# Will this change to a Trainium2 kernel pass its check?

The kernel runs 3 model parts in a row (sana, mpt1b, qwenmoe) on the 8 cores of one Trainium2 chip. It is written with Tile and Bass and kept as a source tree under src/, which a build step joins into one file. The check builds it, runs it in the instruction-level simulator with the race detector on, and compares the outputs with a reference. The source before the change passes.

## The change

~~~diff
--- a/src/mpt1b/loads.py
+++ b/src/mpt1b/loads.py
@@ -2,9 +2,11 @@
 from src.common.split import k_major
 from src.common.stream import Weights
 from src.mpt1b.config import COLS, D, KT, UP
+def flat(run):
+    return run.rearrange("p k n -> p (k n)")
 def spread(kn, layer, name, cuts=(0, 8, KT)):
     w = kn.ins[f"{layer}_w_{name}"][:, :].rearrange("(p k) n -> p k n", k=KT)
-    return Weights(kn, f"{layer}_{name}", cuts, COLS).pieces(lambda a, b, t: [(t[:], w[:, a:b, :])])
+    return Weights(kn, f"{layer}_{name}", cuts, COLS).pieces(lambda a, b, t: [(flat(t[:]), flat(w[:, a:b, :]))])
 def qkv(kn, layer="mpt1b"):
     return [piece for pieces in zip(*(spread(kn, layer, n) for n in "qkv")) for piece in pieces]
 def output(kn):
--- a/src/sana/down.py
+++ b/src/sana/down.py
@@ -9,8 +9,8 @@
     acc = project(kn, "down", kn["g0"], kn["sana_wdown"], s, [HID_P] * (HID_KT - 1) + [HID_P + 1])
     x3 = kn["x3"][:, s, :]
     kn.nc.vector.tensor_tensor(out=x3, in0=kn["res", s][:], in1=acc[:], op=ALU.add)
-    if s < 3:
-        norm.send_stats(kn, ("x3", s), x3[:, 0:256])
+def send_stats(kn, s):
+    norm.send_stats(kn, ("x3", s), kn["x3"][:, s, 0:256])
 def send_rows(kn, slots):
     parts, done = [], []
     for s in slots:
--- a/src/sana/oproj.py
+++ b/src/sana/oproj.py
@@ -17,5 +17,6 @@
     acc = project(kn, "o", kn["g0"], kn["sana_wo"], s, [P] * KT)
     x2 = kn["res", s][:]
     kn.nc.vector.tensor_tensor(out=x2, in0=x2, in1=acc[:], op=ALU.add)
-    norm.send_stats(kn, ("x2", s), x2)
+def send_stats(kn, s):
+    norm.send_stats(kn, ("x2", s), kn["res", s][:])
 
--- a/src/schedule.py
+++ b/src/schedule.py
@@ -60,37 +60,39 @@
     qs = {0: qkv.queries(kn, 0)}
     state.collect(kn)
     kn.const.sequences(kn)
-    for s in range(1, 4):
-        qs[s] = qkv.queries(kn, s)
-        if s > 1:
-            mix.send_mix(kn, s - 2, mix.turn_mix(kn, mixes[s - 2]))
-        mixes[s - 1] = mix.mix(kn, s - 1, qkv.turn_queries(kn, qs[s - 1]))
-    mix.send_mix(kn, 2, mix.turn_mix(kn, mixes[2]))
+    def mix_of(s):
+        mixes[s] = mix.mix(kn, s, qkv.turn_queries(kn, qs[s]))
+    def send_mix(s):
+        mix.send_mix(kn, s, mix.turn_mix(kn, mixes[s]))
+    qs[1] = qkv.queries(kn, 1)
+    mix_of(0)
+    qs[2] = qkv.queries(kn, 2)
+    send_mix(0)
+    mix_of(1)
+    mix_of(2)
+    send_mix(1)
+    qs[3] = qkv.queries(kn, 3)
+    send_mix(2)
+    mix_of(3)
     weights = iter(mpt_loads.qkv(kn))
-    behind(kn, weights, 1, "mix", 2)
-    mixes[3] = mix.mix(kn, 3, qkv.turn_queries(kn, qs[3]))
-    oproj.project_out(kn, 0)
+    kn.stream.load(islice(weights, 2))
+    behind(kn, weights, 2, "mix", 2)
     last = mix.turn_mix(kn, mixes[3], "mix3")
-    oproj.project_out(kn, 1)
-    columns = up.sums(kn)
-    up.send_normal(kn, 0, up.scaled(kn, 0))
-    oproj.project_out(kn, 2)
-    up.spread_sums(kn, columns)
-    for s in range(1, 3):
+    for s in range(3):
+        oproj.project_out(kn, s)
+        if s == 0:
+            columns = up.sums(kn)
+        if s == 2:
+            up.spread_sums(kn, columns)
         up.send_normal(kn, s, up.scaled(kn, s))
+        oproj.send_stats(kn, s)
     behind(kn, weights, 2, "h2", 2)
-    hs = {0: up.up(kn, 0)}
-    hs[1] = up.up(kn, 1)
-    up.send_hidden(kn, 0, hs[0])
-    hs[2] = up.up(kn, 2)
-    up.send_hidden(kn, 1, hs[1])
-    up.send_hidden(kn, 2, hs[2])
-    behind(kn, weights, 3, "hid", 2)
-    down.down(kn, 0)
-    for s in range(1, 3):
+    for s in range(3):
+        up.send_hidden(kn, s, up.up(kn, s))
+    for s in range(3):
         down.down(kn, s)
-        norms.send_first(kn, s - 1)
-    norms.send_first(kn, 2)
+        norms.send_first(kn, s)
+        down.send_stats(kn, s)
     mix.send_mix(kn, 3, last)
     down.send_rows(kn, range(3))
     mpt_qkv.sums(kn)
@@ -100,7 +102,7 @@
     accs, ps = {0: mpt_qkv.begin(kn, 0)}, {}
     early, late = mpt_loads.down(kn)
     weights = iter(mpt_loads.output(kn) + mpt_loads.up(kn) + early)
-    behind(kn, weights, 8, "h1", 2)
+    behind(kn, weights, 14, "h1", 2)
     qk = {0: mpt_qkv.finish(kn, 0, accs[0])}
     attend.slope_rows(kn)
     accs[1] = mpt_qkv.begin(kn, 1)
@@ -111,12 +113,11 @@
     qk[1] = mpt_qkv.finish(kn, 1, accs[1])
     accs[2] = mpt_qkv.begin(kn, 2)
     attend.send_mix(kn, 0, ps[0])
-    behind(kn, weights, 2, "m_mix", 0)
     attend_to(1)
     qk[2] = mpt_qkv.finish(kn, 2, accs[2])
     oproj.project_out(kn, 3)
+    oproj.send_stats(kn, 3)
     attend.send_mix(kn, 1, ps[1])
-    behind(kn, weights, 4, "m_mix", 1)
     attend_to(2)
     mpt_oproj.project(kn, 0)
     attend.send_mix(kn, 2, ps[2])
~~~

## Review

The change moves sends, weight loads and statistics within the schedule, and flattens the copies that spread builds in src/mpt1b/loads.py. This look asks what order src/schedule.py gives before the change and how behind is defined.

~~~text
$ cat -n src/schedule.py | sed -n '1,80p'
1	from itertools import islice
2	from concourse import mybir
3	from src.common import arms, vectors
4	from src.common.base import F32, P
5	from src.common.consts import Constants
6	from src.common.rows import OwnRows
7	from src.mpt1b import attend, norms, out
8	from src.mpt1b import loads as mpt_loads
9	from src.mpt1b import mlp as mpt_mlp
10	from src.mpt1b import oproj as mpt_oproj
11	from src.mpt1b import qkv as mpt_qkv
12	from src.qwenmoe import attend as q_attend
13	from src.qwenmoe import keys
14	from src.qwenmoe import loads as q_loads
15	from src.qwenmoe import norm as q_norm
16	from src.qwenmoe import oproj as q_oproj
17	from src.qwenmoe import qkv as q_qkv
18	from src.sana import down, ln1, loads, mix, oproj, qkv, state, up
19	def head(kn):
20	    load = kn.stream.load
21	    load([ln1.load(kn, 0), ln1.load(kn, 1), ln1.vector_loads(kn)], kn.nc.scalar)
22	    kv = loads.heads(kn, "kv", (0, 4, 8, 12, 17))
23	    load([*kv[0:4], ln1.load(kn, 2), *kv[4:6], ln1.load(kn, 3), *kv[6:]])
24	    load(loads.heads(kn, "q", (0, 8, 17)))
25	    kn.const = Constants(kn)
26	    ln1.prepare(kn)
27	    rows = OwnRows(kn, [oproj.bias_row(kn), up.gain_row(kn), *norms.gain_rows(kn)])
28	    kn.keep("keep_last", [P, 1], F32)
29	    for rank in arms.ranks(kn, mybir.EngineType.Pool):
30	        mix.prepare(kn, rank)
31	        rows.load(rank)
32	    ln1.moments(kn, 0)
33	    ln1.on_act(kn, 1, 0)
34	    vectors.turn(kn, "ln1_vec", kn["vec_rows"])
35	    xs = [ln1.normal(kn, 0)]
36	    ln1.on_act(kn, 1, 1)
37	    xs.append(ln1.normal(kn, 1))
38	    ln1.bias_rows(kn)
39	    qkv.prepare(kn)
40	    later = []
41	    def more(s):
42	        ln1.moments(kn, s)
43	        later.append(ln1.normal(kn, s))
44	    qkv.keys_values(kn, (0, 1), xs, True, [lambda: more(2), lambda: more(3)])
45	    load(loads.output(kn))
46	    load(loads.up(kn))
47	    load(loads.down(kn))
48	    rows.spread()
49	    oproj.residual(kn)
50	    kn.stream.small(up.vector_loads(kn) + norms.gain_loads(kn) + attend.slope_loads(kn))
51	    for prepare in (state.prepare, down.prepare, keys.prepare, attend.prepare, kn.const.attention):
52	        prepare(kn)
53	    qkv.keys_values(kn, (2, 3), later)
54	def behind(kn, pieces, n, *key):
55	    kn.stream.hold("arrived", *key)
56	    kn.stream.load(islice(pieces, n))
57	def sana(kn):
58	    mixes = {}
59	    qkv.prepare_rows(kn)
60	    qs = {0: qkv.queries(kn, 0)}
61	    state.collect(kn)
62	    kn.const.sequences(kn)
63	    for s in range(1, 4):
64	        qs[s] = qkv.queries(kn, s)
65	        if s > 1:
66	            mix.send_mix(kn, s - 2, mix.turn_mix(kn, mixes[s - 2]))
67	        mixes[s - 1] = mix.mix(kn, s - 1, qkv.turn_queries(kn, qs[s - 1]))
68	    mix.send_mix(kn, 2, mix.turn_mix(kn, mixes[2]))
69	    weights = iter(mpt_loads.qkv(kn))
70	    behind(kn, weights, 1, "mix", 2)
71	    mixes[3] = mix.mix(kn, 3, qkv.turn_queries(kn, qs[3]))
72	    oproj.project_out(kn, 0)
73	    last = mix.turn_mix(kn, mixes[3], "mix3")
74	    oproj.project_out(kn, 1)
75	    columns = up.sums(kn)
76	    up.send_normal(kn, 0, up.scaled(kn, 0))
77	    oproj.project_out(kn, 2)
78	    up.spread_sums(kn, columns)
79	    for s in range(1, 3):
80	        up.send_normal(kn, s, up.scaled(kn, s))
~~~

Lines 54-56 of src/schedule.py show that behind holds the stream on the key ("arrived", key) and then loads n pieces; lines 63-71 show the old order of queries, mixes and sends. This look asks what follows in the schedule up to the end of mpt1b.

~~~text
$ cat -n src/schedule.py | sed -n '80,159p'
80	        up.send_normal(kn, s, up.scaled(kn, s))
81	    behind(kn, weights, 2, "h2", 2)
82	    hs = {0: up.up(kn, 0)}
83	    hs[1] = up.up(kn, 1)
84	    up.send_hidden(kn, 0, hs[0])
85	    hs[2] = up.up(kn, 2)
86	    up.send_hidden(kn, 1, hs[1])
87	    up.send_hidden(kn, 2, hs[2])
88	    behind(kn, weights, 3, "hid", 2)
89	    down.down(kn, 0)
90	    for s in range(1, 3):
91	        down.down(kn, s)
92	        norms.send_first(kn, s - 1)
93	    norms.send_first(kn, 2)
94	    mix.send_mix(kn, 3, last)
95	    down.send_rows(kn, range(3))
96	    mpt_qkv.sums(kn)
97	def mpt1b(kn):
98	    mpt_qkv.prepare(kn)
99	    mpt_oproj.prepare(kn)
100	    accs, ps = {0: mpt_qkv.begin(kn, 0)}, {}
101	    early, late = mpt_loads.down(kn)
102	    weights = iter(mpt_loads.output(kn) + mpt_loads.up(kn) + early)
103	    behind(kn, weights, 8, "h1", 2)
104	    qk = {0: mpt_qkv.finish(kn, 0, accs[0])}
105	    attend.slope_rows(kn)
106	    accs[1] = mpt_qkv.begin(kn, 1)
107	    def attend_to(s):
108	        mpt_qkv.turn_qk(kn, s, qk[s])
109	        ps[s] = [attend.scores(kn, s, h) for h in range(2)]
110	    attend_to(0)
111	    qk[1] = mpt_qkv.finish(kn, 1, accs[1])
112	    accs[2] = mpt_qkv.begin(kn, 2)
113	    attend.send_mix(kn, 0, ps[0])
114	    behind(kn, weights, 2, "m_mix", 0)
115	    attend_to(1)
116	    qk[2] = mpt_qkv.finish(kn, 2, accs[2])
117	    oproj.project_out(kn, 3)
118	    attend.send_mix(kn, 1, ps[1])
119	    behind(kn, weights, 4, "m_mix", 1)
120	    attend_to(2)
121	    mpt_oproj.project(kn, 0)
122	    attend.send_mix(kn, 2, ps[2])
123	    norms.send_second(kn, 0)
124	    up.send_normal(kn, 3, up.scaled(kn, 3))
125	    mpt_oproj.project(kn, 1)
126	    columns = mpt_mlp.sums(kn, 0)
127	    norms.send_second(kn, 1)
128	    mpt_oproj.project(kn, 2)
129	    mpt_mlp.spread_sums(kn, 0, columns)
130	    columns = mpt_mlp.sums(kn, 1)
131	    norms.send_second(kn, 2)
132	    hidden = up.up(kn, 3)
133	    mpt_mlp.spread_sums(kn, 1, columns)
134	    hs = {0: mpt_mlp.up(kn, 0)}
135	    up.send_hidden(kn, 3, hidden)
136	    hs[1] = mpt_mlp.up(kn, 1)
137	    kn.stream.hold("m_up", 0)
138	    kn.stream.load(late)
139	    kn.stream.load(keys.load(kn, i) for i in range(3))
140	    kn.stream.load(q_loads.small(kn))
141	    kn.stream.load(q_loads.qkv(kn))
142	    mpt_mlp.turn_hidden(kn, 0, hs[0])
143	    mpt_mlp.down(kn, 0)
144	    down.down(kn, 3)
145	    kn.stream.load(q_loads.values(kn))
146	    mpt_mlp.turn_hidden(kn, 1, hs[1])
147	    kn.ex.settle(1)
148	    for i in range(3):
149	        keys.turn(kn, i)
150	    kn.stream.load(keys.load(kn, i) for i in range(3, 6))
151	    mpt_mlp.down(kn, 1)
152	    out.reduce(kn, 0)
153	    q_norm.send_normal(kn)
154	def last(kn):
155	    hidden = mpt_mlp.up(kn, 2)
156	    for i in range(3, 6):
157	        keys.turn(kn, i)
158	    kn.stream.load(keys.load(kn, i) for i in range(6, 8))
159	    q_qkv.project(kn)
~~~

The same lines left open how the stream and its slots work. This look asks which files of src/ exist.

~~~text
$ wc -l src/*
    1 src/NAME
  206 src/build.py
   22 src/common/arena.py
    5 src/common/arms.py
   14 src/common/base.py
   23 src/common/columns.py
   39 src/common/consts.py
   26 src/common/evac.py
   36 src/common/exchange.py
   17 src/common/kernel.py
   41 src/common/late_mean.py
    6 src/common/matmul.py
   21 src/common/norm.py
    6 src/common/order.py
   23 src/common/pipeline.py
   23 src/common/rank0.py
   32 src/common/rows.py
    9 src/common/softmax.py
   13 src/common/split.py
   41 src/common/stream.py
   11 src/common/transpose.py
   16 src/common/vectors.py
   30 src/main.py
   28 src/memory.py
   40 src/mpt1b/attend.py
    8 src/mpt1b/config.py
   23 src/mpt1b/loads.py
   47 src/mpt1b/mlp.py
   23 src/mpt1b/norms.py
   14 src/mpt1b/oproj.py
   26 src/mpt1b/out.py
   11 src/mpt1b/plan.py
   39 src/mpt1b/qkv.py
   47 src/qwenmoe/attend.py
   10 src/qwenmoe/config.py
   22 src/qwenmoe/keys.py
   22 src/qwenmoe/loads.py
   20 src/qwenmoe/norm.py
   24 src/qwenmoe/oproj.py
    6 src/qwenmoe/plan.py
   29 src/qwenmoe/qkv.py
   22 src/qwenmoe/scratch.py
   15 src/sana/config.py
   24 src/sana/down.py
   49 src/sana/ln1.py
   41 src/sana/loads.py
   26 src/sana/mix.py
   20 src/sana/oproj.py
   12 src/sana/plan.py
    7 src/sana/project.py
   50 src/sana/qkv.py
   23 src/sana/state.py
   42 src/sana/up.py
  191 src/schedule.py
 1622 total
~~~

Lines 103, 114 and 119 of src/schedule.py show holds of 8, 2 and 4 pieces that the change merges into one of 14 on h1; the listing named src/common/stream.py. This look asks how a hold and a load work there.

~~~text
$ cat -n src/common/stream.py | sed -n '1,41p'
1	from src.common.base import BF16, P
2	from src.common.order import hold
3	RING = 12
4	LONG = 1024
5	def cut(src, limit):
6	    run = 2 * src.shape[-1]
7	    return {"max_dma_last_dim": limit} if run > limit and run % limit == 0 else {}
8	class Stream:
9	    def __init__(self, kn):
10	        self.kn, self.tc, self.nc, self.turn = kn, kn.tc, kn.nc, 0
11	        self.ring = [kn.tc.alloc_semaphore(f"stream{i}") for i in range(RING)]
12	    def load(self, pieces, queue=None, limit=LONG):
13	        queue = queue or self.nc.sync
14	        pieces = list(pieces)
15	        for at in range(0, len(pieces), RING):
16	            group = pieces[at : at + RING]
17	            sems = [self.ring[(self.turn + i) % RING] for i in range(len(group))]
18	            self.turn += len(group)
19	            done = {(sem, 16 * len(loads)): [tile] for sem, (tile, loads) in zip(sems, group)}
20	            with self.tc.tile_critical(done=done):
21	                for sem, (_, loads) in zip(sems, group):
22	                    for dst, src in loads:
23	                        queue.dma_start(out=dst, in_=src, **cut(src, limit)).then_inc(sem, 16)
24	    def small(self, pieces):
25	        for _, loads in pieces:
26	            for dst, src in loads:
27	                self.nc.gpsimd.dma_start(out=dst, in_=src)
28	    def hold(self, *event):
29	        hold(self.kn, self.nc.sync, self.kn[("event", *event)], "loads keep clear of the exchange")
30	class Weights:
31	    def __init__(self, kn, name, cuts, columns):
32	        self.cuts, self.tiles = list(zip(cuts, cuts[1:])), []
33	        for i, (a, b) in enumerate(self.cuts):
34	            self.tiles.append(kn.arena.tile(name, [P, b - a, columns], BF16, part=i, at=a * columns * 2))
35	        kn.kept[name] = self
36	    def __getitem__(self, k):
37	        return next(t[:, k - a, :] for (a, b), t in zip(self.cuts, self.tiles) if a <= k < b)
38	    def pieces(self, loads):
39	        return [(t, list(loads(a, b, t))) for (a, b), t in zip(self.cuts, self.tiles)]
40	def piece(tile, *loads):
41	    return tile, list(loads)
~~~

The schedule lines did not show the shape of the mpt1b weight pieces. This look asks which views spread builds before the change and how many pieces each list holds.

~~~text
$ cat -n src/mpt1b/loads.py | sed -n '1,23p'
1	from src.common.base import P
2	from src.common.split import k_major
3	from src.common.stream import Weights
4	from src.mpt1b.config import COLS, D, KT, UP
5	def spread(kn, layer, name, cuts=(0, 8, KT)):
6	    w = kn.ins[f"{layer}_w_{name}"][:, :].rearrange("(p k) n -> p k n", k=KT)
7	    return Weights(kn, f"{layer}_{name}", cuts, COLS).pieces(lambda a, b, t: [(t[:], w[:, a:b, :])])
8	def qkv(kn, layer="mpt1b"):
9	    return [piece for pieces in zip(*(spread(kn, layer, n) for n in "qkv")) for piece in pieces]
10	def output(kn):
11	    src = k_major(kn.ins["mpt1b_w_o"][:, :])
12	    return Weights(kn, "mpt1b_o", (0, 8, KT), COLS).pieces(lambda a, b, t: [(t[:], src[:, a:b, :])])
13	def up(kn, step=2):
14	    w = kn.ins["mpt1b_w_up"][:, :].rearrange("(p k) n -> p k n", k=KT)
15	    return Weights(kn, "mpt_up", range(0, KT + 1, step), UP).pieces(lambda a, b, t: [(t[:], w[:, a:b, :])])
16	def down(kn):
17	    src = k_major(kn.ins["mpt1b_w_down"][:, :])
18	    half = UP // P // 2
19	    parts = [Weights(kn, f"mpt_down{i}", range(half + 1), D) for i in range(2)]
20	    return [w.pieces(lambda a, b, t, i=i: [(t[:], src[:, half * i + a : half * i + b, :])]) for i, w in enumerate(parts)]
21	def down_tile(kn, k):
22	    half = UP // P // 2
23	    return kn[f"mpt_down{k // half}"][k % half]
~~~

Hazards: first, lines 13-23 of src/common/stream.py reuse 12 ring semaphores, and 14 pieces at once wrap; second, stat sends; third, the flattened copies. Printed lines did not show the hold instruction or the rows ring. This look asks where hold, stat_slot, rows and the exchange keys are set.

~~~text
$ grep -rnE 'def hold|stat_slot|"rows"|SLOTS|sets|Ring|kn\.order|after\(|cutoff|\.hold|"stats"|Exchange\(|\["xn|"xn"|\["x",' src
src/mpt1b/config.py:6:SLOTS = 3
src/mpt1b/attend.py:4:from src.mpt1b.config import HEADS, SLOTS
src/mpt1b/attend.py:11:    place = kn.keep("place", [ROWS, SLOTS, P], BF16)
src/mpt1b/attend.py:13:    for p, pattern in ((0, [[0, SLOTS], [1, P]]), (32, [[P, SLOTS], [0, P]])):
src/mpt1b/qkv.py:5:from src.mpt1b.config import COLS, HEADS, KT, SCALE, SLOTS
src/mpt1b/qkv.py:7:    kn.keep("m_v", [P, SLOTS, COLS], BF16)
src/mpt1b/qkv.py:8:    kn.keep("m_kt", [P, HEADS, SLOTS * P], BF16)
src/mpt1b/oproj.py:4:from src.mpt1b.config import COLS, KT, SLOTS
src/mpt1b/oproj.py:6:    for s in range(SLOTS):
src/main.py:24:            kn.kept["x", s] = kn.arena.tile("x", [P, 2240], BF16, part=s, at=4480 * s)
src/main.py:25:        kn.keep("stats", [P, 11, 8, 6], F32)
src/main.py:29:        kn.ex = Exchange(kn, stack, SETS, [kn[t][:] for t in ("g0", "g1", "stats", "q_ht")] + [kn[t][:, :] for t in ("y0", "y1_rows")])
src/qwenmoe/scratch.py:8:    "part": ("g0", 0, (16, 2048), BF16), "rows": ("g1", 0, (16, 2048), BF16),
src/qwenmoe/oproj.py:19:    got, x, y = received(kn), rows(kn), scratch.view(kn, "rows")
src/sana/down.py:3:from src.sana.config import COLS, HID_KT, HID_P, SLOTS
src/sana/down.py:17:        rows, x3 = kn["y0"][SLOTS[s] : SLOTS[s] + P, :], kn["x3"][:, s, :]
src/sana/down.py:23:    at = slice(SLOTS[s], SLOTS[s] + P)
src/sana/mix.py:16:    out = kn["rows"].next()
src/sana/config.py:3:SLOTS = (128, 256, 384, 0)
src/sana/plan.py:8:    "xn": ("r3", 0, 4), "res": ("c", 0, 1), "x3": ("c", 4480, 1),
src/sana/up.py:29:    h = kn["rows"].next()
src/sana/up.py:36:    (mean, r), t, h = late_mean.moments(kn, "sana_mv", "x2", s, EPS, shift(kn, s)), kn.tile("scaled", [P, COLS], F32), kn["rows"].next()
src/sana/qkv.py:11:    kn.kept["rows"] = Padded(kn, "rows", COLS, 5)
src/sana/qkv.py:46:    q = kn["rows"].next()
src/sana/ln1.py:4:from src.sana.config import D, EPS, KT, SLOTS
src/sana/ln1.py:8:    t = kn["x", s]
src/sana/ln1.py:9:    return piece(t, (t[:], kn.ins["sana_x"][SLOTS[s] : SLOTS[s] + P, :]))
src/sana/ln1.py:22:    nc, x, mv = kn.nc, kn["x", s], kn["ln1_mv"][:, s, :]
src/sana/ln1.py:32:    nc.scalar.activation(out=unused[:], in_=kn["x", s][:], accum_out=total[:], **how)
src/sana/ln1.py:35:    mv, r, xn = kn["ln1_mv"][:, s, :], kn.tile("rstd", [P, 1], F32), kn.tile("xn", [P, D], BF16)
src/sana/ln1.py:37:    kn.nc.vector.tensor_scalar(out=xn[:], in0=kn["x", s][:], scalar1=mv[:, 0:1], scalar2=r[:], op0=ALU.subtract, op1=ALU.mult)
src/sana/oproj.py:15:                kn.nc.gpsimd.tensor_tensor(out=kn["res", s][:, a:b], in0=kn["x", s][:, cols], in1=kn["b_o"][:, a:b], op=ALU.add)
src/schedule.py:55:    kn.stream.hold("arrived", *key)
src/schedule.py:137:    kn.stream.hold("m_up", 0)
src/common/norm.py:6:    dst = kn["stats"][0:n, kn.stat_slot(key)]
src/common/norm.py:19:    return moments(kn, kn["stats"][0:n, kn.stat_slot(key)].rearrange("p r c -> p (r c)"), n)
src/common/norm.py:21:    kn.nc.vector.bn_aggr(out=out, in_=kn["stats"][:, kn.stat_slot(key)].rearrange("p r c -> p (r c)"))
src/common/stream.py:28:    def hold(self, *event):
src/common/order.py:3:def hold(kn, engine, event, reason):
src/common/exchange.py:5:    def __init__(self, kn, stack, sets, shared):
(47 lines in all)
~~~

The main.py lines of the grep left the kernel class open. This look asks what src/common/kernel.py gives keep, tile and stat_slot.

~~~text
$ cat -n src/common/kernel.py | sed -n '1,17p'
1	from src.common.evac import Evac
2	class Kernel:
3	    def __init__(self, tc, ins, outs, arena):
4	        self.tc, self.nc, self.ins, self.outs, self.arena = tc, tc.nc, ins, outs, arena
5	        self.tile, self.psum = arena.tile, arena.psum
6	        self.evac = Evac(self.nc)
7	        self.pid = self.nc.sync.partition_id()
8	        self.kept = {}
9	        self.slots = {}
10	        self.stream = self.ex = self.const = self.pipeline = None
11	    def keep(self, name, shape, dtype, slot=None):
12	        t = self.kept[name if slot is None else (name, slot)] = self.tile(name, shape, dtype)
13	        return t
14	    def stat_slot(self, key):
15	        return self.slots.setdefault(key, len(self.slots))
16	    def __getitem__(self, name):
17	        return self.kept[name]
~~~

Stat slots are never reused (kernel.py line 15, a new number per key, 11 in main.py line 25). The ring question stays open. This look asks what the docs say on done and on semaphores reused by tile_critical.

~~~text
$ grep -rnE 'done=|done`|max_dma_last_dim' docs
(library or docs, not printed)
~~~

Open too: the change sends h1 before the x3 statistics. This look asks whether send_first in src/mpt1b/norms.py reads anything that the statistics send provides.

~~~text
$ cat -n src/mpt1b/norms.py | sed -n '1,23p'
1	from src.common import late_mean
2	from src.common.base import BF16, P
3	from src.common.columns import send, turn
4	from src.mpt1b.config import COLS, EPS, KT
5	def gain_rows(kn):
6	    g = kn.keep("gains", [P, 3, COLS], BF16)
7	    names = "mpt1b_g_a", "mpt1b_g_m", "qwenmoe_g_a"
8	    return [(g[:, i, :], kn.ins[n][:]) for i, n in enumerate(names)]
9	def gain_loads(kn):
10	    views = ((n, kn.ins[f"mpt1b_g_{n}"][:].rearrange("(p k) -> p k", k=KT)) for n in "am")
11	    return [late_mean.column_loads(kn, f"m_g_{n}_col", [[(P, 0, v)]]) for n, v in views]
12	def shift(kn, key, s):
13	    return (kn["sana_mv", ("x2", s)] if key == "x3" else kn["late_mv", ("x3", s)])[:, 0:1]
14	def send_scaled(kn, to, key, s, x, gain):
15	    h = kn.tile("m_rows", [P, COLS], BF16)
16	    late_mean.scaled(kn, h[:], x, shift(kn, key, s), kn["gains"][:, gain, :])
17	    send(kn, (to, s), kn["g1"][:, s], turn(kn, h, "m_cols", 2, "act", ways=2), spread=16)
18	def send_first(kn, s):
19	    send_scaled(kn, "h1", "x3", s, kn["x3"][:, s, 0:COLS], 0)
20	def send_second(kn, s):
21	    send_scaled(kn, "m_h2", "m_x2", s, kn["m_x2", s][:], 1)
22	def moments(kn, key, s):
23	    return late_mean.moments(kn, "late_mv", key, s, EPS, shift(kn, key, s))
~~~

Open too: whether five rows tiles suffice for the new order of queries and mixes. This look asks how next in src/common/rows.py cycles.

~~~text
$ cat -n src/common/rows.py | sed -n '1,32p'
1	from src.common import split
2	from src.common.base import BF16, F32, P
3	ROW = 3 * P
4	def spread(dst, src, partitions=P):
5	    return dst, src.partition_broadcast(partitions)
6	class OwnRows:
7	    def __init__(self, kn, wanted):
8	        self.kn, self.wanted = kn, wanted
9	        self.raw = kn.tile("own_rows", [1, sum(dst.shape[1] for dst, _ in wanted)], BF16)
10	    def load(self, rank):
11	        at = 0
12	        for dst, v in self.wanted:
13	            n = dst.shape[1]
14	            for a, b, cols in ((0, n, slice(0, n)),) if v.shape[0] == n else split.own(rank, n):
15	                self.kn.nc.gpsimd.dma_start(out=self.raw[:, at + a : at + b], in_=v[cols].unsqueeze(0))
16	            at += n
17	    def spread(self):
18	        kn, at = self.kn, 0
19	        for dst, _ in self.wanted:
20	            n = dst.shape[1]
21	            ps = kn.psum("aux", [P, n], F32)
22	            kn.nc.tensor.matmul(ps[:], lhsT=kn.const.ones[0:1, :].to_broadcast([1, P]), rhs=self.raw[:, at : at + n], start=True, stop=True)
23	            kn.evac.copy(dst, ps[:], "act")
24	            at += n
25	class Padded:
26	    def __init__(self, kn, name, columns, count):
27	        self.tiles, self.turn = [kn.tile(f"{name}{i}", [P, ROW], BF16) for i in range(count)], 0
28	        for t in self.tiles:
29	            kn.nc.vector.memset(t[:, columns:], 0.0)
30	    def next(self):
31	        self.turn += 1
32	        return self.tiles[(self.turn - 1) % len(self.tiles)]
~~~

Those lines showed next cycling over count tiles, and the grep showed a count of five at src/sana/qkv.py line 11; send_first needs no x3 statistics. This look asks which g0 or g1 slot each send uses, who calls spread with which cuts, and which plans place tiles in x, r3 and r4.

~~~text
$ grep -rnE '[^_]send\(|spread\(kn, "|mpt_loads|loads import|loads\.qkv|\("(x|r3|r4)", |^COLS|^KT|^UP|^HID|^DEPTH|cuts|q_loads|qkv\(kn, |COLS, .*= |KT = |UP, ' src
src/mpt1b/config.py:2:KT = 16
src/mpt1b/config.py:4:COLS = HEADS * E
src/mpt1b/config.py:5:UP = 1024
src/mpt1b/mlp.py:7:from src.mpt1b.loads import down_tile
src/mpt1b/mlp.py:44:    kn.ex.send(("part", s), got, part[:].rearrange("p (r c) -> p r c", c=COLS), "R p S c -> S p R c", spread="rearrange")
src/mpt1b/plan.py:3:    "mpt1b_q": ("r3", 0, 1), "mpt1b_k": ("r3", ROWS, 1), "mpt1b_v": ("r3", 2 * ROWS, 1), "mpt1b_o": ("r4", 0, 1),
src/mpt1b/plan.py:4:    "mpt_up": ("r1", 0, 1), "mpt_down0": ("x", 0, 1), "mpt_down1": ("r2", 0, 1),
src/mpt1b/plan.py:6:    "m_hid": ("b", 0, 2), "m_hid_t": ("b", 4096, 2), "m_part": ("r4", 0, 2),
src/mpt1b/loads.py:5:def spread(kn, layer, name, cuts=(0, 8, KT)):
src/mpt1b/loads.py:7:    return Weights(kn, f"{layer}_{name}", cuts, COLS).pieces(lambda a, b, t: [(t[:], w[:, a:b, :])])
src/mpt1b/loads.py:8:def qkv(kn, layer="mpt1b"):
src/mpt1b/attend.py:40:    send(kn, ("m_mix", s), kn["g0"][:, s], mix)
src/mpt1b/out.py:23:    rank0.send(kn, parts, done)
src/mpt1b/norms.py:17:    send(kn, (to, s), kn["g1"][:, s], turn(kn, h, "m_cols", 2, "act", ways=2), spread=16)
src/main.py:24:            kn.kept["x", s] = kn.arena.tile("x", [P, 2240], BF16, part=s, at=4480 * s)
src/qwenmoe/norm.py:14:    send(kn, ("q_h", 0), kn["q_ht"], out, spread=16)
src/qwenmoe/config.py:2:KT = 16
src/qwenmoe/config.py:5:COLS = HEADS * E
src/qwenmoe/plan.py:3:    "qwenmoe_q": ("r3", 0, 1), "qwenmoe_k": ("r3", ROWS, 1), "qwenmoe_v": ("r3", 2 * ROWS, 1), "q_wo": ("r1", 0, 1),
src/qwenmoe/loads.py:5:from src.mpt1b import loads as mpt_loads
src/qwenmoe/loads.py:8:    return mpt_loads.qkv(kn, "qwenmoe")
src/qwenmoe/oproj.py:15:    rank0.send(kn, [(lambda r: got[SEQS * r : SEQS * (r + 1), :], part)], [got])
src/sana/down.py:21:    rank0.send(kn, parts, done)
src/sana/mix.py:24:    send(kn, ("mix", s), kn["g0"][:, s], cols, spread=16)
src/sana/config.py:4:KT = 18
src/sana/config.py:7:COLS = 280
src/sana/config.py:10:HID_P, HID_KT = 112, 20
src/sana/plan.py:8:    "xn": ("r3", 0, 4), "res": ("c", 0, 1), "x3": ("c", 4480, 1),
src/sana/up.py:33:    send(kn, ("h2", s), kn["g1"][:, s], turn(kn, h, "cols", 3, "act", ways=2), tail=TAIL, spread=16)
src/sana/up.py:42:    send(kn, ("hid", s), kn["g0"][:, s], turn(kn, h[:, 0:COLS], "cols", 4, "dve", ways=4), spread=HID_P // 8)
src/sana/loads.py:6:def heads(kn, names, cuts):
src/sana/loads.py:15:        out.append(Weights(kn, f"sana_w{n}", (*cuts, KT), HW).pieces(loads))
src/sana/loads.py:17:def up(kn, cuts=(0, 8, 16, KT)):
src/sana/loads.py:24:    return Weights(kn, "sana_wup", cuts, COLS).pieces(loads)
src/sana/loads.py:25:def down(kn, cuts=(0, 10, HID_KT)):
src/sana/loads.py:33:    return Weights(kn, "sana_wdown", cuts, COLS).pieces(loads)
src/sana/loads.py:34:def output(kn, cuts=(0, 8, KT)):
src/sana/loads.py:41:    return Weights(kn, "sana_wo", cuts, COLS).pieces(loads)
src/schedule.py:8:from src.mpt1b import loads as mpt_loads
src/schedule.py:14:from src.qwenmoe import loads as q_loads
(62 lines in all)
~~~

The docs grep pointed to docs/trainium-docs/programming-models/02-tile.md lines 118-160 on sections with done and their semaphores. This look asks what is required when two sections share a semaphore, as the ring of 12 does with 14 pieces.

~~~text
$ cat -n docs/trainium-docs/programming-models/02-tile.md | sed -n '130,170p'
(library or docs, not printed)
~~~

Per 02-tile.md, the values in done= are counted from where the section starts, and an increment that a body makes on a listed semaphore is held until the count of the section before it is reached (increments from other cores are not), so 14 pieces on 12 semaphores are ordered. The plans place mpt_down0 in x, the q, k and v weights in r3. The question now is whether the check agrees.

## Verdict

1. The change reorders queries, mixes and sends, sends the statistics of slots 0 to 2 after their columns, moves weight loads and flattens the q, k and v copies that spread builds for mpt1b and qwenmoe.
2. Ring: stream.py lines 15-23 split 14 pieces into 12 and 2. These sections list their semaphores in done=, and the increments are the core's own, so the rule for done= orders them; closed.
3. Weights over xn (r3) and x: the bodies here hold plain DMA loads alone. The holds concern timing (stream.py line 29), and each one made through behind names an earlier arrival.
4. Rows: five tiles cycle (rows.py 30-32). Order is q0 0, q1 1, mix0 2, q2 3, mix1 4, mix2 0, q3 1, mix3 2. Each overwritten tile was turned before; closed.
5. Remote writes: mix, hid and m_mix use g0[:, s]; h2, h1 and m_h2 use g1[:, s]. hid s follows h2 s, which each core sends after project_out s; h1 s follows down s, which needs hid s. Closed by data.
6. Statistics: kernel.py line 15 gives each key its own slot. send_first shifts by the x2 moments (norms.py line 13).
7. Flattening: a k range with full n is contiguous on both sides. The handling of max_dma_last_dim on it was not read in full and stays open, likely harmless. This weighs most; expected result is a pass.

Forecast: passes.

## The check

~~~text
tile_stack_sana_mpt1b_qwenmoe.py: 52 modules, 1473 lines
Relative error of output 0 in the simulator: 2.700e-03
Relative error of output 1 in the simulator: 4.003e-03
Relative error of output 2 in the simulator: 4.783e-03
1 passed
~~~

## What the pass rests on

The check passed, which agrees with the answer. The five rows tiles carry queries and mixes across each other's writes in the new order. This look asks whether queries in src/sana/qkv.py returns such a tile itself and turn_queries reads it later, and where the count of five is set.

~~~text
$ cat -n src/sana/qkv.py | sed -n '1,50p'
1	from src.common.base import BF16, F32, P
2	from src.common.columns import turn
3	from src.common.matmul import accumulate
4	from src.common.rows import Padded
5	from src.sana import ln1
6	from src.sana.config import COLS, HW, KT
7	def prepare(kn):
8	    kn.keep("sana_k", [P, 4, HW], BF16)
9	    kn.keep("sana_v", [P, 4, HW], BF16)
10	def prepare_rows(kn):
11	    kn.kept["rows"] = Padded(kn, "rows", COLS, 5)
12	def k_rows(k):
13	    return P if k < KT - 1 else 65
14	def operands(kn, s, ks):
15	    return [kn["g1"][0 : k_rows(k), s, k, :] for k in ks]
16	def weights(kn, name, ks):
17	    return [kn[f"sana_w{name}"][k][0 : k_rows(k)] for k in ks]
18	def keys_values(kn, slots, xs, apart=False, between=()):
19	    accs = [[kn.psum("acc", [P, HW], F32) for _ in range(2)] for _ in slots]
20	    def multiply(ks, these):
21	        for s in these:
22	            pk, pv = accs[slots.index(s)]
23	            outs = [(pk[:], weights(kn, "k", ks)), (pv[:], weights(kn, "v", ks))]
24	            accumulate(kn, operands(kn, s, ks), outs, first=ks[0] == 0, last=ks[-1] == KT - 1)
25	    first, *rest = ln1.CHUNKS
26	    ahead = first if apart else None
27	    if apart:
28	        for s, x, engine in zip(slots, xs, ("act", "dve")):
29	            if s != slots[0]:
30	                multiply(first, slots[:1])
31	            ln1.turn(kn, first, (s,), [x], engine)
32	    else:
33	        ln1.turn(kn, first, slots, xs, "act")
34	    for i, ks in enumerate(ln1.CHUNKS):
35	        for c in rest[i : i + 1]:
36	            ln1.turn(kn, c, slots, xs, "act")
37	        multiply(ks, slots[1:] if ks is ahead else slots)
38	        for step in between[i : i + 1]:
39	            step()
40	    for s, (pk, pv) in zip(slots, accs):
41	        kn.evac.relu(kn["sana_k"][:, s, :], pk[:], "act")
42	        kn.evac.copy(kn["sana_v"][:, s, :], pv[:], "dve")
43	def queries(kn, s):
44	    pq, ks = kn.psum("acc", [P, HW], F32), range(KT)
45	    kn.kept["event", "q", s] = accumulate(kn, operands(kn, s, ks), [(pq[:], weights(kn, "q", ks))])
46	    q = kn["rows"].next()
47	    kn.evac.relu(q[:, 0:HW], pq[:], "act")
48	    return q
49	def turn_queries(kn, q):
50	    return turn(kn, q, "sana_qt", 3, "dve")
~~~

Lines 46-50 of src/sana/qkv.py show that queries returns the rows tile itself and turn_queries reads it later; line 11 sets the count of five. This run asks what the check says when one tile serves all of these values.

The count of five at line 11 of src/sana/qkv.py keeps each query or mix tile untouched until it is turned. The changed order takes the tiles in the order q0, q1, mix0, q2, mix1, mix2, q3, mix3. With one tile, q1 overwrites q0 before mix_of(0) turns it, and q2 overwrites mix0 before send_mix(0). All writes and reads name the same Python tile; the kernel should run to the end and compute with other slots' rows, which gives wrong values in output 0.

~~~diff
--- a/src/sana/qkv.py
+++ b/src/sana/qkv.py
@@ -8,7 +8,7 @@
     kn.keep("sana_k", [P, 4, HW], BF16)
     kn.keep("sana_v", [P, 4, HW], BF16)
 def prepare_rows(kn):
-    kn.kept["rows"] = Padded(kn, "rows", COLS, 5)
+    kn.kept["rows"] = Padded(kn, "rows", COLS, 1)
 def k_rows(k):
     return P if k < KT - 1 else 65
 def operands(kn, s, ks):
~~~

Likely wrong values: the build and the run should finish without a race or deadlock message, and the comparison with the reference should fail, first at output 0, because queries and mixes of different slots are exchanged.

~~~text
tile_stack_sana_mpt1b_qwenmoe.py: 52 modules, 1473 lines
Relative error of output 0 in the simulator: 1.668e+01
Relative error of output 1 in the simulator: 1.347e+01
Relative error of output 2 in the simulator: 2.260e+00
E   AssertionError: relative error 1.667736e+01 > 2e-2 in output 0
E   assert 16.6773640047865 < 0.02
1 failed
~~~

## Why

The changed kernel passed, with relative errors of 2.700e-03, 4.003e-03 and 4.783e-03. One mechanism behind this lies in the rows tiles: src/sana/qkv.py line 11 sets five, and queries and mixes take them in turn. The changed order gives q0 0, q1 1, mix0 2, q2 3, mix1 4, mix2 0, q3 1 and mix3 2, so each is turned before its tile is taken again. With one tile, q1 is written before q0 is turned; that run ended with an error of 1.668e+01 in output 0 against a limit of 2e-2. The runs do not isolate the reordered sends, the weight loads or the flattened copies, and counts of two to four were not tried. In this kernel, the outputs held with five rows tiles taken in turn, and with one tile in the changed order they were wrong.

Read before the verdict: src/schedule.py:1-80, src/schedule.py:80-159, src/common/stream.py:1-41, src/mpt1b/loads.py:1-23, src/common/kernel.py:1-17, src/mpt1b/norms.py:1-23, src/common/rows.py:1-32, docs/trainium-docs/programming-models/02-tile.md:130-170.
